# Will this change to a Trainium2 kernel pass its check?

The kernel runs 3 model parts in a row (fastc, vitl, phimoe) on the 8 cores of one Trainium2 chip. It is written with Tile and Bass and kept as a source tree under src/, which a build step joins into one file. The check builds it, runs it in the instruction-level simulator with the race detector on, and compares the outputs with a reference. The source before the change passes.

## The change

~~~diff
--- a/src/common/attention.py
+++ b/src/common/attention.py
@@ -5,6 +5,7 @@
 class Attention:
     def __init__(self, k, tag, heads, queries, keys, scale, mix, also):
         self.k, self.nc, self.f, self.also = k, k.nc, k.flags, also
+        self.dup = 2 // len(heads)
         self.heads, self.keys, self.scale, self.mix = heads, keys, scale, mix
         self.bufs = {n: k.tile(f"{tag}_{n}") for n in names_of(keys)}
         self.units = [(h, at) for at in range(0, queries, Q) for h in range(len(heads))]
@@ -59,7 +60,7 @@
             self.f.wait(self.nc.tensor, "attn_reduced", self.s_count - len(self.slots) + 1)
             for a in range(0, width, 512):
                 w = min(512, width - a)
-                mm = self.nc.tensor.matmul(slot[:, a : a + w], lhsT=q[0:D, at + qb * QB : at + qb * QB + QB], rhs=kk[0:D, start + a : start + a + w], start=True, stop=True)
+                mm = self.nc.tensor.matmul(slot[:, a : a + w], lhsT=q[:, at + qb * QB : at + qb * QB + QB], rhs=kk[:, start + a : start + a + w], start=True, stop=True)
             self.s_count = self.f.up("attn_scored", mm)
     def top(self, u, qb):
         nc, neg, part = self.nc, self.bufs["negmax"], self.bufs.get("part")
@@ -123,32 +124,34 @@
         o = self.o[:, 0 : 2 * (D + 1)].rearrange("p (b d) -> p b d", d=D + 1)
         self.f.up("attn_rec", nc.vector.reciprocal(rec[:, u % 2, :], o[:, :, D : D + 1].rearrange("p b o -> p (b o)")))
         self.f.wait(nc.vector, "attn_rec", u + 1)
-        wide = rec[:, u % 2, :].unsqueeze(2).to_broadcast([128, 2, D])
-        self.f.up("attn_norm", nc.vector.tensor_tensor(mixq[:, g % 2, :, h * D : h * D + D], o[:, :, 0:D], wide, OP.mult))
+        shape = [128, 2, self.dup, D]
+        wide = rec[:, u % 2, :].unsqueeze(2).unsqueeze(3).to_broadcast(shape)
+        out = mixq[:, g % 2, :, h * D : h * D + D * self.dup].rearrange("p b (e d) -> p b e d", d=D)
+        self.f.up("attn_norm", nc.vector.tensor_tensor(out, o[:, :, 0:D].unsqueeze(2).to_broadcast(shape), wide, OP.mult))
     def turn(self, u):
         if (u + 1) % len(self.heads):
             return
-        nc, g, w = self.nc, u // len(self.heads), D * len(self.heads)
+        nc, g = self.nc, u // len(self.heads)
         self.f.wait(nc.tensor, "attn_norm", u + 1)
         self.f.wait(nc.tensor, "attn_row", self.m_count)
         out = self.r[:, 256:384].bitcast(BF16)
         for qb in range(2):
-            mm = nc.tensor.transpose(out[0:w, qb * QB : qb * QB + QB], self.bufs["mixq"][:, g % 2, qb, :], self.k.tile("eye")[:])
+            mm = nc.tensor.transpose(out[:, qb * QB : qb * QB + QB], self.bufs["mixq"][:, g % 2, qb, :], self.k.tile("eye")[:])
         self.f.up("attn_turned", mm)
     def evac(self, u):
         if (u + 1) % len(self.heads):
             return
-        nc, g, w = self.nc, u // len(self.heads), D * len(self.heads)
-        self.f.wait(nc.vector, "attn_turned", g + 1)
+        nc, g = self.nc, u // len(self.heads)
+        self.f.wait(nc.scalar, "attn_turned", g + 1)
         _, at = self.units[u]
         out = self.r[:, 256:384].bitcast(BF16)
-        self.evacs = self.f.up("attn_evac", nc.vector.tensor_copy(self.mix(at), out[0:w, 0:Q]))
-def plan(tag, heads, units, keys, first, last):
+        self.evacs = self.f.up("attn_evac", nc.scalar.copy(self.mix(at), out[:, 0:Q]))
+def plan(tag, units, keys, first, last):
     shapes = dict(
         negmax=([128, 2 * units], BF16),
         part=([128, 2, 4], F32),
         prob=([128, 2, keys // 128, Q], BF16),
-        mixq=([128, 2, 2, D * heads], BF16),
+        mixq=([128, 2, 2, 2 * D], BF16),
         rec=([128, 2, 2], F32),
     )
     return [Buf(f"{tag}_{n}", *shapes[n], first, last) for n in names_of(keys)]
--- a/src/common/context.py
+++ b/src/common/context.py
@@ -1,11 +1,12 @@
 from src.common.arena import Arena
+from src.common.exchange import Exchange
 from src.common.flags import Flags
 from src.common.stream import Stream
 class Ctx:
     def __init__(self, tc, ins, outs, stack, bufs, stages):
         self.tc, self.nc, self.ins, self.outs = tc, tc.nc, ins, outs
         self.arena = Arena(tc, stack, bufs, stages)
-        self.flags, self.stream = Flags(tc), Stream(tc)
+        self.flags, self.stream, self.exchange = Flags(tc), Stream(tc), Exchange(tc)
         self.columns, self.act_set = {}, None
     def src(self, name):
         t = self.ins[name]
--- a/src/common/exchange.py
+++ b/src/common/exchange.py
@@ -1,11 +1,20 @@
+from contextlib import ExitStack
 from src.common.types import GROUPS
-def everywhere(k, out, src, pattern, tile):
-    return _broadcast(k, out, src, tile, repeat=pattern)
-def turn_over(k, out, src, pattern, tile):
-    return _broadcast(k, out, src, tile, rearrange=pattern)
-def _broadcast(k, out, src, tile, **how):
-    with k.tc.collective(replica_groups=GROUPS, shared_outs=[tile], sems=1) as cc:
-        (recv,) = cc.sems
-        inc = cc.remote_dma_broadcast_einops(out, src, remote_sem=recv, **how)
-        cc.wait_inc(recv, inc, acquire=[tile])
+class Exchange:
+    def __init__(self, tc):
+        self.tc, self.stack, self.cc, self.landing = tc, None, None, []
+    def open(self, *landing):
+        assert self.cc is None
+        self.stack, self.landing = ExitStack(), [t[:] for t in landing]
+        self.cc = self.stack.enter_context(self.tc.collective(replica_groups=GROUPS, shared_outs=self.landing, sems=1))
+    def everywhere(self, out, src, pattern):
+        return self.send([(out, src)], repeat=pattern)
+    def turn_over(self, pairs, pattern):
+        return self.send(pairs, rearrange=pattern)
+    def send(self, pairs, **how):
+        (recv,) = self.cc.sems
+        inc = sum(self.cc.remote_dma_broadcast_einops(out, src, remote_sem=recv, **how) for out, src in pairs)
+        self.cc.wait_inc(recv, inc, acquire=self.landing)
+        self.stack.close()
+        self.cc = None
 
--- a/src/common/gather.py
+++ b/src/common/gather.py
@@ -1,9 +1,7 @@
-from src.common.types import CORES, GROUPS
+from src.common.types import CORES
 def rows(k, pairs):
-    with k.tc.collective(replica_groups=GROUPS, shared_outs=[a[:] for _, a in pairs], sems=1) as cc:
-        (recv,) = cc.sems
-        inc = [cc.remote_dma_broadcast_einops(a[:], own, remote_sem=recv, repeat="R p f -> S p R f") for own, a in pairs]
-        cc.wait_inc(recv, sum(inc), acquire=[a[:] for _, a in pairs])
+    k.exchange.open(*[a for _, a in pairs])
+    k.exchange.send([(a[:], own) for own, a in pairs], repeat="R p f -> S p R f")
 def store(k, out, tile):
     k.nc.sync.dma_start(out=out.rearrange("(r p) f -> p r f", r=CORES), in_=tile[:])
 
--- a/src/fastc/attend.py
+++ b/src/fastc/attend.py
@@ -2,7 +2,6 @@
 from src.fastc import config as c
 def run(k):
     q, kk, v, nat = (k.tile(n) for n in ("q_aug", "k_aug", "v_ext", "mix_nat"))
-    k.nc.gpsimd.memset(nat[:], 0.0)
     mix = lambda at: nat[:, c.HALO + at : c.HALO + at + 256]
     Attention(k, "fa", [(q, kk, lambda b: v[:, b, :])], c.TOKENS, c.TOKENS, c.SCALE, mix, [v, nat]).run()
 
--- a/src/fastc/config.py
+++ b/src/fastc/config.py
@@ -12,15 +12,15 @@
 SCALE = 0.125
 W_F1UP = Weight("w_f1up", "fastc_w_f1up", D, HID, "cols", 4)
 W_F1DOWN = Weight("w_f1down", "fastc_w_f1down", HID, D, "rows", 4)
-W_O = Weight("w_o", "fastc_w_o", D, D, part=HEAD)
+W_O = Weight("w_o", "fastc_w_o", D, D)
 W_PW1 = Weight("w_pw1", "fastc_w_pw1", D, 2 * D)
 W_PW2 = Weight("w_pw2", "fastc_w_pw2", D, D)
 W_F2UP = Weight("w_f2up", "fastc_w_f2up", D, HID, "cols", 4)
 W_F2DOWN = Weight("w_f2down", "fastc_w_f2down", HID, D, "rows", 4)
 FFN1 = dict(tag="f1", gain="g_f1", bias="b_f1", up=W_F1UP, b_up="b_f1up", down=W_F1DOWN, b_down="b_f1down", n=WIN)
 FFN2 = dict(tag="f2", gain="g_f2", bias="b_f2", up=W_F2UP, b_up="b_f2up", down=W_F2DOWN, n=OUT)
-EARLY = [("g_f1", 4), ("b_f1", 4), ("b_f1up", 16), ("b_f1down", 4), ("g_a", 4), ("b_a", 4), ("b_qk", 1), ("b_o", 4), ("g_c", 4), ("b_c", 4), ("b_pw1", 8)]
-LATE = [("taps", 36), ("g_dw", 4), ("b_dw", 4), ("b_pw2", 4), ("g_f2", 4), ("b_f2", 4), ("b_f2up", 16)]
+EARLY = [("g_f1", 4), ("b_f1", 4), ("b_f1up", 16), ("b_f1down", 4), ("g_a", 4), ("b_a", 4), ("b_qk", 1)]
+LATE = [("b_o", 4), ("g_c", 4), ("b_c", 4), ("b_pw1", 8), ("taps", 36), ("g_dw", 4), ("b_dw", 4), ("b_pw2", 4), ("g_f2", 4), ("b_f2", 4), ("b_f2up", 16)]
 ALL8 = ("core_a", "core_b", "hbm")
 SHARDS = {
     "fastc_w_q": (None, ALL8),
--- a/src/fastc/load.py
+++ b/src/fastc/load.py
@@ -4,7 +4,7 @@
 from src.fastc import config as c
 def window(k):
     nc, x, tok = k.nc, k.src("fastc_x"), k.tile("x_tok")
-    pid = nc.sync.partition_id()
+    pid = nc.scalar.partition_id()
     b = c.FIRST_B - c.HALO
     low = nc.s_assert_within(pid * c.A - ((pid + 7) // 8) * c.HALO, 0, c.TOKENS - c.HALO)
     high = nc.s_assert_within(pid * c.B + (c.FIRST_B + c.B) - (pid // 7) * c.HALO, 0, c.TOKENS - c.HALO)
@@ -17,22 +17,22 @@
             (0, 4, 0, low),
             (84, 4, 1, high),
         )
-    ])
-def vectors(k):
+    ], nc.scalar)
+def vectors(k, group, names, engine):
     get = lambda n: [(0, 0, params.whole(k.src(f"fastc_{n}")))]
     row = lambda n, col: (0, col, k.src(f"fastc_{n}").rearrange("(o p) -> o p", o=1))
     special = {"b_qk": [row("b_q", 0), row("b_k", c.HEAD)], "taps": [(0, 0, k.src("fastc_taps").rearrange("j (c p) -> (j c) p", p=128))]}
-    for group, names in (("early", c.EARLY), ("late", c.LATE)):
-        params.load(k, group, names, {n: special[n] if n in special else get(n) for n, _ in names}, k.nc.scalar)
+    params.load(k, group, names, {n: special[n] if n in special else get(n) for n, _ in names}, engine)
 def rows(k):
     for tile, name in (("bv_row", "b_v"), ("b_row", "b_f2down"), ("g_out", "g_out"), ("b_out", "b_out")):
-        k.stream.load([k.tile(tile)], [(k.tile(tile)[:], k.src(f"fastc_{name}").partition_broadcast(128))], k.nc.scalar)
-def weights(k):
+        k.stream.load([k.tile(tile)], [(k.tile(tile)[:], k.src(f"fastc_{name}").partition_broadcast(128))])
+def early_weights(k):
     c.W_F1UP.load(k)
     c.W_F1DOWN.load(k)
     w = k.tile("w_qkv")
     parts = [(w[:, :, i * 64 : i * 64 + 64], k.src(f"fastc_w_{n}").rearrange("(c p) n -> p c n", p=128)) for i, n in enumerate("qkv")]
     k.stream.load([w], parts)
+def late_weights(k):
     for weight in (c.W_O, c.W_PW1, c.W_PW2, c.W_F2UP, c.W_F2DOWN):
         weight.load(k)
 def turn_window(k, ring):
--- a/src/fastc/mix.py
+++ b/src/fastc/mix.py
@@ -1,4 +1,3 @@
-from src.common import exchange
 from src.common.project import held_weights
 from src.common.types import OP
 from src.fastc import config as c
@@ -9,12 +8,13 @@
         cut = lambda start: nat[:, start : start + 8 * n].rearrange("p (r t) -> p r t", t=n)
         nc.vector.tensor_copy(win[:, :, at : at + n], cut(first))
         nc.vector.tensor_copy(win[:, :, at + n : at + n + h], cut(first + n)[:, :, 0:h])
-    exchange.turn_over(k, got[:], win[:], "R p S t -> S p R t", got[:])
+    pairs = [(got[0:64, 1:9, :], win[0:64, :, :]), (got[64:128, 0:8, :], win[64:128, :, :])]
+    k.exchange.turn_over(pairs, "R p S t -> S p R t")
 def project(k, x, out, ring):
     nc, got = k.nc, k.tile("mix_got")
     for m in range(c.CH):
         ps = ring.next()
-        first = held_weights(k, ps[:, 0 : c.WIN], c.W_O, lambda r: got[:, r, :], m * 128, m * 128 + 128)
+        first = held_weights(k, ps[:, 0 : c.WIN], c.W_O, lambda r: got[:, 2 * r + 1, :], m * 128, m * 128 + 128)
         m or k.stream.gate(first)
         nc.vector.scalar_tensor_tensor(out[:, m, :], ps[:, 0 : c.WIN], k.col("b_o", m), x[:, m, :], OP.add, OP.add)
 
--- a/src/fastc/plan.py
+++ b/src/fastc/plan.py
@@ -23,13 +23,13 @@
         Buf("qk", [P, 8, c.OWN], BF16, "qkv", "qkv"),
         Buf("qk_c", [P, 3, c.OWN], BF16, "qkv", "qkv"),
         Buf("qk_s", [P, 3, c.OWN], BF16, "qkv", "qkv"),
-        Buf("q_aug", [c.HEAD + 1, c.TOKENS], BF16, "qkv", "attn"),
-        Buf("k_aug", [c.HEAD + 1, c.TOKENS], BF16, "qkv", "attn"),
-        Buf("v_ext", [P, 10, c.HEAD + 1], BF16, "qkv", "attn"),
+        Buf("q_aug", [P, c.TOKENS], BF16, "f1", "attn"),
+        Buf("k_aug", [P, c.TOKENS], BF16, "f1", "attn"),
+        Buf("v_ext", [P, 10, c.HEAD + 1], BF16, "f1", "attn"),
         Buf("bv_row", [P, c.HEAD], BF16, "start", "qkv"),
-        Buf("mix_nat", [c.HEAD, 1408], BF16, "attn", "mix"),
-        Buf("mix_win", [c.HEAD, 8, c.WIN], BF16, "mix", "mix"),
-        Buf("mix_got", [c.HEAD, 8, c.WIN], BF16, "start", "mix"),
+        Buf("mix_nat", [P, 1408], BF16, "f1", "mix"),
+        Buf("mix_win", [P, 8, c.WIN], BF16, "mix", "mix"),
+        Buf("mix_got", [P, 9, c.WIN], BF16, "start", "mix"),
         Buf("h_c", wide(c.WIN), BF16, "conv", "conv"),
         Buf("gate", [P, c.WIN], F32, "conv", "conv"),
         Buf("glu", wide(c.WIN), BF16, "conv", "conv"),
@@ -46,17 +46,17 @@
         Buf("res_b", [P, c.D], F32, "leave", "leave"),
         Buf("res_a", [c.A, c.D], F32, "leave", "leave"),
         Buf("y0_b", [P, c.D], BF16, "leave", "v_mix"),
-        Buf("y0_a", [c.A, c.D], BF16, "leave", "v_in"),
-        Buf("y0_all_b", [P, 8, c.D], BF16, "v_in", "v_in"),
-        Buf("y0_all_a", [c.A, 8, c.D], BF16, "v_in", "v_in"),
+        Buf("y0_a", [c.A, c.D], BF16, "leave", "v_mix"),
+        Buf("y0_all_b", [P, 8, c.D], BF16, "leave", "v_mix"),
+        Buf("y0_all_a", [c.A, 8, c.D], BF16, "leave", "v_mix"),
         Buf("w_qkv", [P, c.CH, 192], BF16, "start", "qkv"),
     ]
     for w, last in ((c.W_F1UP, "f1"), (c.W_F1DOWN, "f1"), (c.W_O, "mix"), (c.W_PW1, "conv"), (c.W_PW2, "conv"), (c.W_F2UP, "f2"), (c.W_F2DOWN, "leave")):
-        out += weight_bufs(w, "start", last, BF16)
-    out += params.plan("early", c.EARLY, "start", "start", "conv") + params.plan("late", c.LATE, "start", "qkv", "f2")
+        out += weight_bufs(w, "start" if last == "f1" else "qkv", last, BF16)
+    out += params.plan("early", c.EARLY, "start", "start", "qkv") + params.plan("late", c.LATE, "start", "qkv", "f2")
     for tag, n, first, last in (("f1", c.WIN, "f1", "f1"), ("a", c.WIN, "qkv", "qkv"), ("c", c.WIN, "conv", "conv"), ("dw", c.OUT, "conv", "conv"), ("f2", c.OUT, "f2", "f2")):
         out += norm.plan(tag, c.CH, n, first, last)
-    out += attention.plan("fa", 1, c.TOKENS // 256, c.TOKENS, "attn", "attn")
+    out += attention.plan("fa", c.TOKENS // 256, c.TOKENS, "attn", "attn")
     for tag in ("rb", "ra"):
         out += norm.row_plan(tag, "leave", "leave")
     return out
--- a/src/fastc/qkv.py
+++ b/src/fastc/qkv.py
@@ -1,9 +1,16 @@
-from src.common import exchange, norm
+from src.common import norm
 from src.common.consts import swap_halves
 from src.common.project import held_rows, held_weights
 from src.common.types import ACT, OP, P
 from src.fastc import config as c
 CHUNKS = ((0, 3), (3, 6), (6, 8))
+def constants(k):
+    nc, q_aug, k_aug = k.nc, k.tile("q_aug"), k.tile("k_aug")
+    nc.gpsimd.memset(q_aug[c.HEAD :, :], 0.0)
+    nc.gpsimd.memset(k_aug[c.HEAD :, :], 0.0)
+    nc.gpsimd.memset(k_aug[c.HEAD : c.HEAD + 1, :], 1.0)
+    nc.gpsimd.memset(k.tile("v_ext")[:, :, c.HEAD : c.HEAD + 1], 1.0)
+    nc.gpsimd.memset(k.tile("mix_nat")[:], 0.0)
 def spread(k, x, bank):
     nc, own, al = k.nc, k.tile("h_own"), k.tile("h_all")
     cen, rstd = norm.feature_norm(k, "a", x, bank, k.tile("mean512"))
@@ -12,14 +19,12 @@
         nc.vector.tensor_tensor(own[:, :, at : at + n], cen[:, :, src : src + n], r, OP.mult)
     for i in range(c.CH):
         nc.vector.tensor_scalar(own[:, i, :], own[:, i, :], k.col("g_a", i), k.col("b_a", i), OP.mult, OP.add)
-    exchange.everywhere(k, al[:], own[:], "R p c t -> S p R c t", al[:])
+    k.exchange.everywhere(al[:], own[:], "R p c t -> S p R c t")
 def project(k, ring):
     nc, al, w = k.nc, k.tile("h_all"), k.tile("w_qkv")
     qk, qc, qs, table, swap = (k.tile(n) for n in ("qk", "qk_c", "qk_s", "cos_t", "swap"))
     q_aug, k_aug, v = k.tile("q_aug"), k.tile("k_aug"), k.tile("v_ext")
     swap_halves(k, swap, 32)
-    nc.gpsimd.memset(k_aug[c.HEAD : c.HEAD + 1, :], 1.0)
-    nc.gpsimd.memset(v[:, :, c.HEAD : c.HEAD + 1], 1.0)
     for lo, hi in CHUNKS:
         n = (hi - lo) * c.OWN
         view = lambda ps: ps[:, 0:n].rearrange("p (r t) -> p r t", t=c.OWN)
--- a/src/fastc/rope.py
+++ b/src/fastc/rope.py
@@ -3,7 +3,7 @@
 def load(k):
     nat = k.tile("cos_n")
     copies = [(nat[:, i, :, :], k.src(f"fastc_{n}").rearrange("(b p) d -> p b d", p=128)) for i, n in enumerate(("cos", "sin"))]
-    k.stream.load([nat], copies, k.nc.scalar)
+    k.stream.load([nat], copies)
 def make(k, ring):
     nc, nat, rep, table = k.nc, k.tile("cos_n"), k.tile("cos_r"), k.tile("cos_t")
     for g in range(4):
--- a/src/phimoe/leave.py
+++ b/src/phimoe/leave.py
@@ -1,4 +1,3 @@
-from src.common import exchange
 from src.common.types import F32, OP
 from src.phimoe import config as c
 def project(k, ring):
@@ -11,7 +10,8 @@
 def finish(k):
     nc, got, x, y = k.nc, k.tile("p_all"), k.tile("p_x")[:, 7, :], k.tile("y2")
     parts = nc.dram_tensor("p_parts", [8, c.OWN, c.D], F32)
-    exchange.everywhere(k, parts[:, :, :], k.tile("p_part")[:], "R p f -> S R p f", parts[:, :, :])
+    k.exchange.open(parts[:, :, :])
+    k.exchange.everywhere(parts[:, :, :], k.tile("p_part")[:], "R p f -> S R p f")
     for s in range(2):
         src = parts[:, :, :].rearrange("(h s) b n -> s b h n", s=2)[s]
         nc.sync.dma_start(got[s * c.OWN : s * c.OWN + c.OWN, :, :], src)
--- a/src/phimoe/plan.py
+++ b/src/phimoe/plan.py
@@ -10,7 +10,7 @@
         Buf("p_turn", [P, P], BF16, "v_leave", "p_in"),
         Buf("p_swap", [P, P], BF16, "v_leave", "v_leave"),
         Buf("p_mask", [c.ROWS, c.OWN], F32, "v_leave", "p_attn"),
-        Buf("p_x", [c.SEQS, 8, c.HALF], BF16, "v_leave", "p_out"),
+        Buf("p_x", [c.SEQS, 8, c.HALF], BF16, "v_down", "p_out"),
         Buf("p_xn", [c.SEQS, c.HALF], BF16, "p_in", "p_in"),
         Buf("p_pick32", [c.SEQS, c.OWN], F32, "v_up", "v_leave"),
         Buf("p_pick", [c.SEQS, c.OWN], BF16, "v_leave", "p_in"),
--- a/src/schedule.py
+++ b/src/schedule.py
@@ -40,15 +40,18 @@
     ar = k.arena
     low, high, one = Ring(ar, [0, 1, 2, 3]), Ring(ar, [4, 5, 6, 7]), Ring(ar, [7])
     f_load.window(k)
-    f_load.vectors(k)
+    f_load.vectors(k, "early", f_config.EARLY, k.nc.scalar)
+    f_load.early_weights(k)
+    f_rope.load(k)
     f_load.rows(k)
-    f_rope.load(k)
+    f_load.vectors(k, "late", f_config.LATE, k.nc.sync)
     f_conv.edges(k)
-    f_load.weights(k)
     consts.make(k)
     f_load.turn_window(k, low)
     turn(k, "early", low)
     ar.enter("f1")
+    k.exchange.open(k.tile("h_all"))
+    f_qkv.constants(k)
     hid = f_ffn.hidden(k, k.tile("x0"), f_config.FFN1, high, low, 2)
     f_ffn.down(k, k.tile("x0"), k.tile("x1"), f_config.FFN1, hid, high)
     ar.enter("qkv")
@@ -58,7 +61,9 @@
     f_conv.diagonals(k)
     f_qkv.project(k, low)
     ar.enter("attn")
+    f_load.late_weights(k)
     v_load.first(k)
+    k.exchange.open(k.tile("mix_got"))
     f_attend.run(k)
     ar.enter("mix")
     f_mix.send(k)
@@ -73,6 +78,8 @@
     ar.enter("f2")
     hid = f_ffn.hidden(k, k.tile("x3"), f_config.FFN2, high, low, 3)
     ar.enter("leave")
+    k.exchange.open(k.tile("vx_all"))
+    v_qkv.constants(k)
     f_leave.finish(k, k.tile("x3"), hid, high)
 def vitl(k):
     ar = k.arena
@@ -85,6 +92,7 @@
     v_qkv.project(k, low)
     ar.enter("v_attn")
     v_load.third(k)
+    k.exchange.open(k.tile("v_got"))
     v_attend.run(k)
     ar.enter("v_mix")
     v_mix.send(k)
--- a/src/vitl/mix.py
+++ b/src/vitl/mix.py
@@ -1,10 +1,10 @@
-from src.common import exchange, norm
+from src.common import norm
 from src.common.project import held_rows
 from src.common.types import BF16, OP
 from src.vitl import config as c
 def send(k):
     got = k.tile("v_got")
-    exchange.turn_over(k, got[:], k.tile("v_mix")[:], "R p (S t) -> S p R t", got[:])
+    k.exchange.turn_over([(got[:], k.tile("v_mix")[:])], "R p (S t) -> S p R t")
 def residual(k):
     res, y0 = k.tile("v_res"), k.tile("y0_b")
     for i in range(2):
--- a/src/vitl/plan.py
+++ b/src/vitl/plan.py
@@ -14,10 +14,10 @@
         Buf("vb_v", [P, P], F32, "mix", "v_in"),
         Buf("vx_n", [P, c.HALF], BF16, "v_in", "v_in"),
         Buf("vx_own", [P, c.IN, c.OWN], BF16, "v_in", "v_in"),
-        Buf("vx_all", [P, 8, c.IN, c.OWN], BF16, "v_in", "v_in"),
-        Buf("v_ext2", [P, 8, 2, c.HEAD + 1], BF16, "v_in", "v_attn"),
+        Buf("vx_all", [P, 8, c.IN, c.OWN], BF16, "leave", "v_in"),
+        Buf("v_ext2", [P, 8, 2, c.HEAD + 1], BF16, "leave", "v_attn"),
         Buf("v_mix", [P, c.TOKENS], BF16, "v_attn", "v_mix"),
-        Buf("v_got", [P, 8, c.OWN], BF16, "v_attn", "v_mix"),
+        Buf("v_got", [P, 8, c.OWN], BF16, "v_in", "v_mix"),
         Buf("v_res", [P, c.D], F32, "v_in", "v_down"),
         Buf("vo_row", [P, c.D], BF16, "attn", "v_mix"),
         Buf("vd_row", [P, c.D], BF16, "attn", "v_mix"),
@@ -25,12 +25,12 @@
         Buf("v_h", [P, c.CH, c.OWN], BF16, "v_mix", "v_up"),
         Buf("v_bup", [P, 32], F32, "v_up", "v_up"),
         Buf("v_hid", [P, 32, c.OWN], BF16, "v_up", "v_down"),
-        Buf("y1", [P, c.D], BF16, "v_down", "p_in"),
-        Buf("y1_all", [P, 8, c.D], BF16, "p_in", "p_in"),
+        Buf("y1", [P, c.D], BF16, "v_down", "p_out"),
+        Buf("y1_all", [P, 8, c.D], BF16, "v_down", "p_out"),
     ]
-    out += attention.plan("va", 2, 2 * c.TOKENS // 256, c.TOKENS, "v_attn", "v_attn")
+    out += attention.plan("va", 2 * c.TOKENS // 256, c.TOKENS, "v_attn", "v_attn")
     for h in range(2):
-        out += [Buf(f"v_q{h}", [c.HEAD + 1, c.TOKENS], BF16, "v_in", "v_attn"), Buf(f"v_k{h}", [c.HEAD + 1, c.TOKENS], BF16, "v_in", "v_attn")]
+        out += [Buf(f"v_{n}{h}", [P, c.TOKENS], BF16, "leave", "v_attn") for n in "qk"]
     out += weight_bufs(c.W_O, "attn", "v_mix", BF16)
     out += weight_bufs(c.W_UP, ["attn"] * 3 + ["conv"] * 5, "v_up", BF16)
     out += weight_bufs(c.W_DOWN, ["conv"] * 3 + ["v_attn"] * 5, "v_down", BF16)
--- a/src/vitl/qkv.py
+++ b/src/vitl/qkv.py
@@ -1,7 +1,14 @@
-from src.common import exchange, norm
+from src.common import norm
 from src.common.project import held_rows, held_weights
 from src.common.types import ACT, BF16, OP, P
 from src.vitl import config as c
+def constants(k):
+    nc = k.nc
+    nc.gpsimd.memset(k.tile("v_ext2")[:, :, :, c.HEAD : c.HEAD + 1], 1.0)
+    for h in range(2):
+        nc.gpsimd.memset(k.tile(f"v_q{h}")[c.HEAD :, :], 0.0)
+        nc.gpsimd.memset(k.tile(f"v_k{h}")[c.HEAD :, :], 0.0)
+        nc.gpsimd.memset(k.tile(f"v_k{h}")[c.HEAD : c.HEAD + 1, :], 1.0)
 def spread(k, ring):
     nc, xn, own, al = k.nc, k.tile("vx_n"), k.tile("vx_own"), k.tile("vx_all")
     y0 = k.tile("y0_b")
@@ -10,13 +17,10 @@
     for j in range(c.IN):
         nc.tensor.transpose(ps[:, j * 128 : j * 128 + 128], xn[:, j * 128 : j * 128 + 128], k.tile("eye")[:])
     nc.vector.tensor_copy(own[:].rearrange("p c t -> p (c t)"), ps[:, 0:512])
-    exchange.everywhere(k, al[:], own[:], "R p c t -> S p R c t", al[:])
+    k.exchange.everywhere(al[:], own[:], "R p c t -> S p R c t")
 def project(k, ring):
     nc, al, w, v = k.nc, k.tile("vx_all"), k.tile("vw_qkv"), k.tile("v_ext2")
     bias = k.tile("vb_qk")
-    for h in range(2):
-        nc.gpsimd.memset(v[:, :, h, c.HEAD : c.HEAD + 1], 1.0)
-        nc.gpsimd.memset(k.tile(f"v_k{h}")[c.HEAD : c.HEAD + 1, :], 1.0)
     for half in range(2):
         tokens = slice(half * 512, half * 512 + 512)
         for i, name in enumerate("qk"):
~~~

## Review

The change moves openings of collectives to earlier stages in src/schedule.py. In which order do stages, loads and exchanges stand in that file?

~~~text
$ cat -n src/schedule.py | sed -n '1,80p'
1	from contextlib import ExitStack
2	from src.common import consts
3	from src.common.arena import Ring
4	from src.common.context import Ctx
5	from src.common.params import turn
6	from src.common.tables import LOGS, SILU, switch
7	from src.fastc import attend as f_attend
8	from src.fastc import config as f_config
9	from src.fastc import conv as f_conv
10	from src.fastc import ffn as f_ffn
11	from src.fastc import leave as f_leave
12	from src.fastc import load as f_load
13	from src.fastc import mix as f_mix
14	from src.fastc import plan as f_plan
15	from src.fastc import qkv as f_qkv
16	from src.fastc import rope as f_rope
17	from src.phimoe import attend as p_attend
18	from src.phimoe import leave as p_leave
19	from src.phimoe import load as p_load
20	from src.phimoe import plan as p_plan
21	from src.phimoe import prepare as p_prepare
22	from src.phimoe import qkv as p_qkv
23	from src.vitl import attend as v_attend
24	from src.vitl import fold as v_fold
25	from src.vitl import leave as v_leave
26	from src.vitl import load as v_load
27	from src.vitl import mix as v_mix
28	from src.vitl import mlp as v_mlp
29	from src.vitl import plan as v_plan
30	from src.vitl import qkv as v_qkv
31	STAGES = ["start", "f1", "qkv", "attn", "mix", "conv", "f2", "leave", "v_in", "v_attn", "v_mix", "v_up", "v_down", "v_leave", "p_in", "p_attn", "p_out"]
32	def run(tc, ins, outs):
33	    with ExitStack() as stack:
34	        bufs = consts.plan("start", "p_out") + f_plan.bufs() + v_plan.bufs() + p_plan.bufs()
35	        k = Ctx(tc, ins, outs, stack, bufs, STAGES)
36	        fastc(k)
37	        vitl(k)
38	        phimoe(k)
39	def fastc(k):
40	    ar = k.arena
41	    low, high, one = Ring(ar, [0, 1, 2, 3]), Ring(ar, [4, 5, 6, 7]), Ring(ar, [7])
42	    f_load.window(k)
43	    f_load.vectors(k)
44	    f_load.rows(k)
45	    f_rope.load(k)
46	    f_conv.edges(k)
47	    f_load.weights(k)
48	    consts.make(k)
49	    f_load.turn_window(k, low)
50	    turn(k, "early", low)
51	    ar.enter("f1")
52	    hid = f_ffn.hidden(k, k.tile("x0"), f_config.FFN1, high, low, 2)
53	    f_ffn.down(k, k.tile("x0"), k.tile("x1"), f_config.FFN1, hid, high)
54	    ar.enter("qkv")
55	    f_qkv.spread(k, k.tile("x1"), high)
56	    turn(k, "late", low)
57	    f_rope.make(k, low)
58	    f_conv.diagonals(k)
59	    f_qkv.project(k, low)
60	    ar.enter("attn")
61	    v_load.first(k)
62	    f_attend.run(k)
63	    ar.enter("mix")
64	    f_mix.send(k)
65	    turn(k, "vitl", low)
66	    v_fold.run(k, high)
67	    f_mix.project(k, k.tile("x1"), k.tile("x2"), low)
68	    ar.enter("conv")
69	    f_conv.gated(k, k.tile("x2"), high, low)
70	    v_load.second(k)
71	    f_conv.taps(k, low)
72	    f_conv.project(k, k.tile("x2"), k.tile("x3"), high, low)
73	    ar.enter("f2")
74	    hid = f_ffn.hidden(k, k.tile("x3"), f_config.FFN2, high, low, 3)
75	    ar.enter("leave")
76	    f_leave.finish(k, k.tile("x3"), hid, high)
77	def vitl(k):
78	    ar = k.arena
79	    low, high, wide = Ring(ar, [0, 1, 2, 3]), Ring(ar, [4, 5, 6, 7]), Ring(ar, [6, 7])
80	    ar.enter("v_in")
~~~

The lines gave the stage order start, f1, qkv, attn, mix and onward, with the f_load calls of start among lines 42 to 49. How do the counters and waits of the attention loop in src/common/attention.py stand before the change?

~~~text
$ cat -n src/common/attention.py | sed -n '1,80p'
1	from src.common.arena import Buf
2	from src.common.types import ACT, AX, BF16, F32, OP
3	D, Q, QB = 64, 256, 128
4	NAMES = ["attn_" + n for n in ("scored", "reduced", "topped", "rowed", "row", "keyed", "exp", "mixed", "rec", "norm", "turned", "evac")]
5	class Attention:
6	    def __init__(self, k, tag, heads, queries, keys, scale, mix, also):
7	        self.k, self.nc, self.f, self.also = k, k.nc, k.flags, also
8	        self.heads, self.keys, self.scale, self.mix = heads, keys, scale, mix
9	        self.bufs = {n: k.tile(f"{tag}_{n}") for n in names_of(keys)}
10	        self.units = [(h, at) for at in range(0, queries, Q) for h in range(len(heads))]
11	        self.n_t = keys // 256
12	        one = keys % 1024 != 0
13	        self.pieces = [(a, min(512, keys - a)) for a in range(0, keys, 512)] if one else [(0, keys)]
14	        banks = [k.arena.banks(b, 1) for b in range(4)] if one else [k.arena.banks(b, 2) for b in (0, 2)]
15	        self.slots, self.t_ring = banks, [k.arena.banks(b) for b in (4, 5)]
16	        self.o, self.r = k.arena.banks(6), k.arena.banks(7)
17	        self.s_count = self.d_count = self.m_count = self.tr_count = self.evacs = 0
18	    def run(self):
19	        n, f = len(self.units), self.f
20	        f.enter(NAMES)
21	        done = {}
22	        with self.k.tc.tile_critical(name="attention", done=done):
23	            for s in range(-2, n + 3):
24	                self.step(s, n)
25	            tiles = [t for h in self.heads for t in h[:2]] + [*self.bufs.values(), *self.also]
26	            tiles += [self.k.tile("eye"), *self.slots, *self.t_ring, self.o, self.r]
27	            f.close(done, "attn_evac", tiles)
28	    def step(self, s, n):
29	        has = lambda u: 0 <= u < n
30	        t = lambda j: self.t(s, j) if has(s) else None
31	        if has(s + 2):
32	            self.scores(s + 2, 0)
33	        t(0)
34	        t(1)
35	        if has(s - 2):
36	            self.norm(s - 2)
37	            self.turn(s - 2)
38	        if has(s + 2):
39	            self.top(s + 2, 0)
40	        if has(s - 1):
41	            self.values(s - 1, 0)
42	        for j in range(2, self.n_t - 1):
43	            t(j)
44	        if has(s - 2):
45	            self.evac(s - 2)
46	        if has(s + 2):
47	            self.scores(s + 2, 1)
48	            self.top(s + 2, 1)
49	        if has(s + 1):
50	            self.row(s + 1)
51	        t(self.n_t - 1)
52	        if has(s - 1):
53	            self.values(s - 1, 1)
54	    def scores(self, u, qb):
55	        h, at = self.units[u]
56	        q, kk, _ = self.heads[h]
57	        for start, width in self.pieces:
58	            slot = self.slots[self.s_count % len(self.slots)]
59	            self.f.wait(self.nc.tensor, "attn_reduced", self.s_count - len(self.slots) + 1)
60	            for a in range(0, width, 512):
61	                w = min(512, width - a)
62	                mm = self.nc.tensor.matmul(slot[:, a : a + w], lhsT=q[0:D, at + qb * QB : at + qb * QB + QB], rhs=kk[0:D, start + a : start + a + w], start=True, stop=True)
63	            self.s_count = self.f.up("attn_scored", mm)
64	    def top(self, u, qb):
65	        nc, neg, part = self.nc, self.bufs["negmax"], self.bufs.get("part")
66	        col = neg[:, 2 * u + qb : 2 * u + qb + 1]
67	        many = len(self.pieces) > 1
68	        for i, (_, width) in enumerate(self.pieces):
69	            slot = self.slots[self.d_count % len(self.slots)]
70	            self.f.wait(nc.vector, "attn_scored", self.d_count + 1)
71	            out = part[:, qb, i : i + 1] if many else col
72	            red = nc.vector.tensor_reduce(out, slot[:, 0:width], AX.X, OP.max, negate=not many)
73	            self.d_count = self.f.up("attn_reduced", red)
74	        if many:
75	            self.f.wait(nc.vector, "attn_reduced", self.d_count)
76	            red = nc.vector.tensor_reduce(col, part[:, qb, 0 : len(self.pieces)], AX.X, OP.max, negate=True)
77	            self.f.up("attn_topped", red)
78	    def row(self, u):
79	        nc, (h, at) = self.nc, self.units[u]
80	        q = self.heads[h][0]
~~~

In attention.py scores read q rows 0 to 63 (line 62). Which waits order the rest of the attention loop, from row to the evacuation?

~~~text
$ cat -n src/common/attention.py | sed -n '80,156p'
80	        q = self.heads[h][0]
81	        if len(self.pieces) > 1:
82	            self.f.wait(nc.tensor, "attn_topped", 2 * u + 2)
83	        else:
84	            self.f.wait(nc.tensor, "attn_reduced", 2 * u + 2)
85	        self.f.wait(nc.tensor, "attn_evac", self.evacs)
86	        for qb in range(2):
87	            neg = self.bufs["negmax"][:, 2 * u + qb : 2 * u + qb + 1]
88	            mm = nc.tensor.matmul(self.r[0:1, qb * QB : qb * QB + QB], lhsT=neg, rhs=self.k.tile("eye")[:], start=True, stop=True)
89	        self.m_count = self.f.up("attn_rowed", mm)
90	        self.f.wait(nc.scalar, "attn_rowed", u + 1)
91	        self.f.up("attn_row", nc.scalar.copy(q[D : D + 1, at : at + Q], self.r[0:1, 0:Q]))
92	    def t(self, u, j):
93	        nc, (h, at) = self.nc, self.units[u]
94	        q, kk, _ = self.heads[h]
95	        count = u * self.n_t + j
96	        bank, prob = self.t_ring[count % 2], self.bufs["prob"]
97	        self.f.wait(nc.tensor, "attn_row", u + 1)
98	        self.f.wait(nc.tensor, "attn_exp", count - 1)
99	        for i in range(2):
100	            b = 2 * j + i
101	            mm = nc.tensor.matmul(bank[:, i * Q : i * Q + Q], lhsT=kk[:, b * 128 : b * 128 + 128], rhs=q[:, at : at + Q], start=True, stop=True)
102	        self.f.up("attn_keyed", mm)
103	        self.f.wait(nc.scalar, "attn_keyed", count + 1)
104	        self.f.wait(nc.scalar, "attn_mixed", 2 * (u - 1))
105	        out = prob[:, u % 2, 2 * j : 2 * j + 2, :]
106	        act = nc.scalar.activation(out, bank[:].rearrange("p (b q) -> p b q", q=Q), ACT.Exp, scale=self.scale)
107	        self.f.up("attn_exp", act)
108	    def values(self, u, qb):
109	        nc, (h, _) = self.nc, self.units[u]
110	        v, prob, blocks = self.heads[h][2], self.bufs["prob"], self.keys // 128
111	        self.f.wait(nc.tensor, "attn_exp", (u + 1) * self.n_t)
112	        self.f.wait(nc.tensor, "attn_norm", u)
113	        out = self.o[:, qb * (D + 1) : (qb + 1) * (D + 1)]
114	        for b in range(blocks):
115	            mm = nc.tensor.matmul(out, lhsT=prob[:, u % 2, b, qb * QB : qb * QB + QB], rhs=v(b), start=b == 0, stop=b == blocks - 1)
116	        self.f.up("attn_mixed", mm)
117	    def norm(self, u):
118	        nc, (h, _) = self.nc, self.units[u]
119	        g = u // len(self.heads)
120	        rec, mixq = self.bufs["rec"], self.bufs["mixq"]
121	        self.f.wait(nc.vector, "attn_mixed", 2 * u + 2)
122	        self.f.wait(nc.vector, "attn_turned", g - 1)
123	        o = self.o[:, 0 : 2 * (D + 1)].rearrange("p (b d) -> p b d", d=D + 1)
124	        self.f.up("attn_rec", nc.vector.reciprocal(rec[:, u % 2, :], o[:, :, D : D + 1].rearrange("p b o -> p (b o)")))
125	        self.f.wait(nc.vector, "attn_rec", u + 1)
126	        wide = rec[:, u % 2, :].unsqueeze(2).to_broadcast([128, 2, D])
127	        self.f.up("attn_norm", nc.vector.tensor_tensor(mixq[:, g % 2, :, h * D : h * D + D], o[:, :, 0:D], wide, OP.mult))
128	    def turn(self, u):
129	        if (u + 1) % len(self.heads):
130	            return
131	        nc, g, w = self.nc, u // len(self.heads), D * len(self.heads)
132	        self.f.wait(nc.tensor, "attn_norm", u + 1)
133	        self.f.wait(nc.tensor, "attn_row", self.m_count)
134	        out = self.r[:, 256:384].bitcast(BF16)
135	        for qb in range(2):
136	            mm = nc.tensor.transpose(out[0:w, qb * QB : qb * QB + QB], self.bufs["mixq"][:, g % 2, qb, :], self.k.tile("eye")[:])
137	        self.f.up("attn_turned", mm)
138	    def evac(self, u):
139	        if (u + 1) % len(self.heads):
140	            return
141	        nc, g, w = self.nc, u // len(self.heads), D * len(self.heads)
142	        self.f.wait(nc.vector, "attn_turned", g + 1)
143	        _, at = self.units[u]
144	        out = self.r[:, 256:384].bitcast(BF16)
145	        self.evacs = self.f.up("attn_evac", nc.vector.tensor_copy(self.mix(at), out[0:w, 0:Q]))
146	def plan(tag, heads, units, keys, first, last):
147	    shapes = dict(
148	        negmax=([128, 2 * units], BF16),
149	        part=([128, 2, 4], F32),
150	        prob=([128, 2, keys // 128, Q], BF16),
151	        mixq=([128, 2, 2, D * heads], BF16),
152	        rec=([128, 2, 2], F32),
153	    )
154	    return [Buf(f"{tag}_{n}", *shapes[n], first, last) for n in names_of(keys)]
155	def names_of(keys):
156	    return ["negmax", "prob", "mixq", "rec"] + ["part"] * (keys % 1024 != 0)
~~~

In attention.py every wait names an earlier count, and row 64 is written at line 91. The changed exchange asserts nothing is open. In which order do spreads, gathers and sends follow in schedule.py lines 77 to 119?

~~~text
$ cat -n src/schedule.py | sed -n '77,119p'
77	def vitl(k):
78	    ar = k.arena
79	    low, high, wide = Ring(ar, [0, 1, 2, 3]), Ring(ar, [4, 5, 6, 7]), Ring(ar, [6, 7])
80	    ar.enter("v_in")
81	    switch(k, LOGS)
82	    v_qkv.spread(k, low)
83	    f_leave.send(k)
84	    v_mix.residual(k)
85	    v_qkv.project(k, low)
86	    ar.enter("v_attn")
87	    v_load.third(k)
88	    v_attend.run(k)
89	    ar.enter("v_mix")
90	    v_mix.send(k)
91	    v_mix.project(k, low)
92	    v_mix.normed(k, high)
93	    ar.enter("v_up")
94	    p_load.run(k)
95	    switch(k, SILU)
96	    v_mlp.up(k, low)
97	    ar.enter("v_down")
98	    switch(k, LOGS)
99	    v_mlp.down(k, wide)
100	    ar.enter("v_leave")
101	    v_leave.next_layer(k)
102	def phimoe(k):
103	    ar = k.arena
104	    low, high = Ring(ar, [0, 1, 2, 3]), Ring(ar, [4, 5, 6, 7])
105	    turn(k, "phimoe", low)
106	    p_prepare.keys(k, high)
107	    p_prepare.rotation(k)
108	    p_prepare.mask(k)
109	    ar.enter("p_in")
110	    v_leave.send(k)
111	    p_qkv.normed(k, low)
112	    p_qkv.project(k, low)
113	    ar.enter("p_attn")
114	    p_attend.scores(k, low)
115	    p_attend.softmax(k)
116	    p_attend.mix(k, low)
117	    ar.enter("p_out")
118	    p_leave.project(k, high)
119	    p_leave.finish(k)
~~~

Lines 77 to 119 show no exchange between the opening of v_got and its send. In attention.py evac moves to Scalar, while turn (lines 132, 133) waits attn_norm and attn_row and names no attn_evac count. Where does docs/ speak of the race detector?

~~~text
$ grep -rnE 'race detect|happens.before|vector clock|race_detect|[Dd]ata race' docs
(library or docs, not printed)
~~~

Is there any wait on attn_evac in src/ other than line 85, and where is Attention used?

~~~text
$ grep -rnE 'attn_evac|evacs|Attention\(|TOKENS =|HEAD =|CORES =|OWN =' src
src/vitl/config.py:2:D, HALF, HID, HEAD = 1024, 512, 4096, 64
src/vitl/config.py:4:TOKENS, OWN = 1024, 128
src/vitl/config.py:12:W_DOWN = Weight("vw_down", "vitl_w_down", HID, D, "rows", 8)
src/vitl/attend.py:6:    Attention(k, "va", heads, c.TOKENS, c.TOKENS, c.SCALE, lambda at: mix[:, at : at + 256], [v, mix]).run()
src/common/attention.py:17:        self.s_count = self.d_count = self.m_count = self.tr_count = self.evacs = 0
src/common/attention.py:27:            f.close(done, "attn_evac", tiles)
src/common/attention.py:85:        self.f.wait(nc.tensor, "attn_evac", self.evacs)
src/common/attention.py:145:        self.evacs = self.f.up("attn_evac", nc.vector.tensor_copy(self.mix(at), out[0:w, 0:Q]))
src/common/types.py:10:CORES = 8
src/fastc/config.py:2:D, HID, HEADS, HEAD = 512, 2048, 8, 64
src/fastc/config.py:6:OWN = A + B
src/fastc/config.py:14:W_F1DOWN = Weight("w_f1down", "fastc_w_f1down", HID, D, "rows", 4)
src/fastc/config.py:19:W_F2DOWN = Weight("w_f2down", "fastc_w_f2down", HID, D, "rows", 4)
src/fastc/attend.py:7:    Attention(k, "fa", [(q, kk, lambda b: v[:, b, :])], c.TOKENS, c.TOKENS, c.SCALE, mix, [v, nat]).run()
~~~

The grep over src/ shows line 85 as the one wait on attn_evac, and fastc/attend.py passes one head. The change moves b_o, g_c, b_c and b_pw1 from the early to the late vectors. Where does src/fastc/conv.py use those columns?

~~~text
$ cat -n src/fastc/conv.py | sed -n '1,54p'
1	import numpy as np
2	from concourse import bass
3	from src.common import norm
4	from src.common.project import held_weights
5	from src.common.tables import SILU, switch
6	from src.common.types import ACT, OP
7	from src.fastc import config as c
8	def edges(k):
9	    flags = np.ones((8, 2), np.float32)
10	    flags[0, 0] = flags[7, 1] = 0.0
11	    table = k.nc.inline_tensor(flags, name="edge_flags")
12	    pid = k.nc.sync.partition_id()
13	    row = table[bass.ds(pid, 1), :].rearrange("o e -> (o e)").partition_broadcast(128)
14	    k.stream.load([k.tile("edge")], [(k.tile("edge")[:], row)])
15	def diagonals(k):
16	    diag, eye = k.tile("tap_diag"), k.tile("eye")
17	    for i in range(c.TAPS * c.CH):
18	        k.nc.gpsimd.tensor_scalar(diag[:, i, :], eye[:], k.col("taps", i), 0.5, OP.mult, OP.mult)
19	def gated(k, x, bank, ring):
20	    nc, h, glu = k.nc, k.tile("h_c"), k.tile("glu")
21	    cen, rstd = norm.feature_norm(k, "c", x, bank, k.tile("mean512"))
22	    switch(k, SILU)
23	    norm.apply_features(k, cen, rstd[:], h, "g_c", "b_c")
24	    n, half, gate = c.WIN, k.tile("half_b"), k.tile("gate")
25	    for m in range(c.CH):
26	        ps = ring.next()
27	        a, g = ps[:, 0:n], ps[:, n : 2 * n]
28	        held_weights(k, g, c.W_PW1, lambda j: h[:, j, :], c.D + m * 128, c.D + m * 128 + 128)
29	        held_weights(k, a, c.W_PW1, lambda j: h[:, j, :], m * 128, m * 128 + 128)
30	        nc.vector.tensor_scalar(half[:, m : m + 1], k.col("b_pw1", c.CH + m), 0.5, None, OP.mult)
31	        nc.scalar.activation(gate[:], g, ACT.Tanh, scale=0.5, bias=half[:, m : m + 1])
32	        nc.vector.tensor_scalar(gate[:], gate[:], 1.0, None, OP.add)
33	        nc.vector.scalar_tensor_tensor(glu[:, m, :], a, k.col("b_pw1", m), gate[:], OP.add, OP.mult)
34	    edge, e = k.tile("edge"), c.HALO
35	    for i, at in ((0, 0), (1, n - e)):
36	        nc.vector.tensor_scalar(glu[:, :, at : at + e], glu[:, :, at : at + e], edge[:, i : i + 1], None, OP.mult)
37	def taps(k, ring):
38	    nc, diag, glu, conv = k.nc, k.tile("tap_diag"), k.tile("glu"), k.tile("conv")
39	    for m in range(c.CH):
40	        ps = ring.next()
41	        for j in range(c.TAPS):
42	            nc.tensor.matmul(ps[:, 0 : c.OUT], lhsT=diag[:, j * c.CH + m, :], rhs=glu[:, m, j : j + c.OUT], start=j == 0, stop=j == c.TAPS - 1)
43	        nc.scalar.copy(conv[:, m, :], ps[:, 0 : c.OUT])
44	def project(k, x, out, bank, ring):
45	    nc, act, conv = k.nc, k.tile("act"), k.tile("conv")
46	    cen, rstd = norm.feature_norm(k, "dw", conv, bank, k.tile("mean512"))
47	    switch(k, SILU)
48	    for m in range(c.CH):
49	        nc.vector.tensor_tensor(conv[:, m, :], cen[:, m, :], rstd[:], OP.mult)
50	        nc.scalar.activation(act[:, m, :], conv[:, m, :], ACT.Silu, scale=k.col("g_dw", m), bias=k.col("b_dw", m))
51	    for m in range(c.CH):
52	        ps = ring.next()
53	        held_weights(k, ps[:, 0 : c.OUT], c.W_PW2, lambda j: act[:, j, :], m * 128, m * 128 + 128)
54	        nc.vector.scalar_tensor_tensor(out[:, m, :], ps[:, 0 : c.OUT], k.col("b_pw2", m), x[:, m, c.HALO : c.HALO + c.OUT], OP.add, OP.add)
~~~

Conv reads moved columns after the late turn. Docs grep pointed to memories/02-psum.md lines 189 and 206. What order does the detector demand on one PSUM bank?

~~~text
$ cat -n docs/trainium-docs/memories/02-psum.md | sed -n '180,225p'
(library or docs, not printed)
~~~

The bank page says unordered accesses by two engines in one bank and quadrant are reported. Line 10 of attention.py derives the unit list from the token count. What is TOKENS in src/fastc/config.py, and hence how many units run?

~~~text
$ cat -n src/fastc/config.py | sed -n '1,32p'
1	from src.common.stream import Weight
2	D, HID, HEADS, HEAD = 512, 2048, 8, 64
3	CH = D // 128
4	TOKENS, A, B, HALO, TAPS = 1280, 32, 128, 4, 9
5	FIRST_B = 8 * A
6	OWN = A + B
7	WIN_A, WIN_B = A + 2 * HALO, B + 2 * HALO
8	WIN = WIN_A + WIN_B
9	B0 = WIN_A
10	OUT = WIN - 2 * HALO
11	HALF = WIN // 2
12	SCALE = 0.125
13	W_F1UP = Weight("w_f1up", "fastc_w_f1up", D, HID, "cols", 4)
14	W_F1DOWN = Weight("w_f1down", "fastc_w_f1down", HID, D, "rows", 4)
15	W_O = Weight("w_o", "fastc_w_o", D, D, part=HEAD)
16	W_PW1 = Weight("w_pw1", "fastc_w_pw1", D, 2 * D)
17	W_PW2 = Weight("w_pw2", "fastc_w_pw2", D, D)
18	W_F2UP = Weight("w_f2up", "fastc_w_f2up", D, HID, "cols", 4)
19	W_F2DOWN = Weight("w_f2down", "fastc_w_f2down", HID, D, "rows", 4)
20	FFN1 = dict(tag="f1", gain="g_f1", bias="b_f1", up=W_F1UP, b_up="b_f1up", down=W_F1DOWN, b_down="b_f1down", n=WIN)
21	FFN2 = dict(tag="f2", gain="g_f2", bias="b_f2", up=W_F2UP, b_up="b_f2up", down=W_F2DOWN, n=OUT)
22	EARLY = [("g_f1", 4), ("b_f1", 4), ("b_f1up", 16), ("b_f1down", 4), ("g_a", 4), ("b_a", 4), ("b_qk", 1), ("b_o", 4), ("g_c", 4), ("b_c", 4), ("b_pw1", 8)]
23	LATE = [("taps", 36), ("g_dw", 4), ("b_dw", 4), ("b_pw2", 4), ("g_f2", 4), ("b_f2", 4), ("b_f2up", 16)]
24	ALL8 = ("core_a", "core_b", "hbm")
25	SHARDS = {
26	    "fastc_w_q": (None, ALL8),
27	    "fastc_w_k": (None, ALL8),
28	    "fastc_w_v": (None, ALL8),
29	    "fastc_b_q": (ALL8,),
30	    "fastc_b_k": (ALL8,),
31	    "fastc_b_v": (ALL8,),
32	}
~~~

TOKENS is 1280, so five units of 256 run with n_t 5. The change lets the y0_all tiles begin at leave. Does src/fastc/leave.py open an exchange in finish?

~~~text
$ cat -n src/fastc/leave.py | sed -n '1,25p'
1	from src.common import gather, norm
2	from src.common.project import held_rows
3	from src.common.types import OP
4	from src.fastc import config as c
5	PARTS = (("b", c.B0, c.B), ("a", 0, c.A))
6	def finish(k, x, hid, rings):
7	    nc = k.nc
8	    for part, at, n in PARTS:
9	        res, y0 = k.tile(f"res_{part}"), k.tile(f"y0_{part}")
10	        turned = rings.next()
11	        for m in range(c.CH):
12	            nc.tensor.transpose(turned[0:n, m * 128 : m * 128 + 128], x[:, m, at : at + n], k.tile("eye32")[:])
13	        nc.vector.scalar_tensor_tensor(res[:], k.tile("b_row")[0:n, :], 0.5, turned[0:n, :], OP.mult, OP.add)
14	        ps = rings.next()
15	        held_rows(k, ps[0:n, :], lambda j: hid[:, j, at : at + n], lambda j: c.W_F2DOWN.at(k, j, 0, c.D), 16)
16	        nc.vector.scalar_tensor_tensor(res[:], ps[0:n, :], 0.5, res[:], OP.mult, OP.add)
17	        stats = norm.row_stats(k, f"r{part}", res[:], k.tile("eps5"))
18	        norm.row_apply(k, res[:], res[:], stats)
19	        nc.vector.tensor_tensor(res[:], res[:], k.tile("g_out")[0:n, :], OP.mult)
20	        nc.vector.tensor_tensor(y0[:], res[:], k.tile("b_out")[0:n, :], OP.add)
21	def send(k):
22	    gather.rows(k, [(k.tile(f"y0_{p}")[:], k.tile(f"y0_all_{p}")) for p in "ba"])
23	    out = k.outs[0]
24	    gather.store(k, out[0 : c.FIRST_B, :], k.tile("y0_all_a"))
25	    gather.store(k, out[c.FIRST_B :, :], k.tile("y0_all_b"))
~~~

fastc leave.finish opens no exchange. Lines 85, 122, 132 and 133 of attention.py give turn no count from the moved evacuation in the last units. Memory stays open, and so does whether Tile adds synchronisation inside tile_critical. Does the check report the unordered Scalar read and TensorE write of bank 7?

## Verdict

1. The change moves evac from Vector to Scalar. turn still waits attn_norm and attn_row (attention.py 132, 133); the one attn_evac wait in src/ is in row (85).
2. Before: norm(u) followed evac(u-1) on Vector, so attn_norm u+1 told TensorE that bank 7 columns 256 to 384 had been read.
3. Now fastc has one head, 1280/256 = 5 units and n_t = 5. Evac(2) is in step 4 after exp(4,3), the 24th attn_exp; t(4,4) waits 24-1 = 23. In step 5 turn(3) waits attn_norm 4, which comes from values(3) and attn_exp 20. Row and t run out after unit 4. Nothing read orders evac(2) before turn(3), nor evac(3) before turn(4).
4. Earlier units are covered: t(u+2,1) waits exp(u+1,4), behind evac(u-1). Vitl is covered: values(7) waits exp 32, behind evac(5).
5. The columns of row 64 of q that scores(u) reads are still zero then: row(u) writes them after waiting for the reductions of unit u (81 to 91).
6. Early openings meet no second exchange (schedule.py 51 to 92, fastc/leave.py 6 to 20). Moved columns are read in mix and conv, after the late turn.
7. Open: the arena sum, Tile inside critical sections. The risk that weighs most is step 3: the detector likely reports the PSUM bank conflict.

Forecast: data race.

## The check

~~~text
tile_stack_fastc_vitl_phimoe.py: 41 modules, 1380 lines
E   concourse.bass_interp.WorkerRaceCondition: Worker process crashed during simulation: 1 (exit code 1), 2 (exit code 1), 3 (exit code 1), 4 (exit code 1), 5 (exit code 1), 6 (exit code 1), 7 (exit code 1), 8 (exit code 1)
E   Worker 1 raised bass_rust.PsumBankConflict: PSUM bank conflict (core 0): PE WRITE(bank7x1dt_float32_872) and the earlier Activation READ(bank7x1dt_float32_872) both use PSUM bank 7, partitions 0-31, and nothing orders them: the earlier instruction is Activation instruction #76 and engine PE is only synchronized with Activation instructions through #74. Two engines may not access one 2048-byte PSUM bank within the same 32-partition quadrant at the same time, reads included and whether or not their bytes overlap (here partitions 0-127 on Activation and 0-127 on PE): the bank is one single-ported RAM per partition and the hardware does not arbitrate. On trn2 the NEFF runs to completion and NRT reports TRAINIUM_NC_ERROR_TYPE_PSUM_COLLISION (NRT_EXEC_COMPLETED_WITH_ERR, code 1004), a colliding read can return corrupted data and a colliding Activation or DVE write is mostly dropped; measured for every pairing of a PE write, an Activation read or write and a DVE read or write in one block, clean across quadrants and across banks. Order the two with a semaphore wait, or put them on diffe
E   Prior Instruction I-1261 : ACT TensorCopy wait:S[attn_turned]>=3 out=[dt.bfloat16@mix_nat_308_set+516:[[1408, 128], [1, 256]]] in=[dt.bfloat16@bank7x1dt_float32_872_set+512:[[1024, 128], [1, 256]]]  update:S[attn_evac]++1 layer=timed_kernel
E   Current Instruction I-1283 :  PE Matmult wait:S[attn_norm]>=4 out=[dt.bfloat16@bank7x1dt_float32_872_set+512:[[1024, 128], [1, 128]]] in=[dt.bfloat16@eye_273_set:[[128, 128], [1, 128]], dt.bfloat16@fa_mixq_862_set+256:[[512, 128], [1, 128]]] start_tensor_calc=True stop_tensor_calc=True is_transpose=True tile_size=(128, 128) tile_position=(0, 0)  layer=timed_kernel
E   Prior READ AP: PhysicalAccessPattern(ap=[[1024, 128], [1, 256]], offset=512, dtype=dt.bfloat16, dynamic_ap_info=None, memref='bank7x1dt_float32_872', memsetref='bank7x1dt_float32_872_set', shape_register=None, bass_ap=None)
E   Current WRITE AP: PhysicalAccessPattern(ap=[[1024, 128], [1, 128]], offset=512, dtype=dt.bfloat16, dynamic_ap_info=None, memref='bank7x1dt_float32_872', memsetref='bank7x1dt_float32_872_set', shape_register=None, bass_ap=None)
E   Prior Instruction Traceback:
E     File "test_sim_stack_fastc_vitl_phimoe.py", line 1161, in test_tile_stack_fastc_vitl_phimoe
E       _rtest()
E     File "test_sim_stack_fastc_vitl_phimoe.py", line 867, in test_tile_stack_fastc_vitl_phimoe
E       _ret = tile_stack_fastc_vitl_phimoe_kernel(tc, ins, outs)
E     File "src/main.py:8, in tile_stack_fastc_vitl_phimoe_kernel
E       schedule__run(tc, ins, outs)
E     File "src/schedule.py:36, in schedule__run
E       schedule__fastc(k)
E     File "src/schedule.py:67, in schedule__fastc
E       fastc_attend__run(k)
E     File "src/fastc/attend.py:6, in fastc_attend__run
E       common_attention__Attention(k, "fa", [(q, kk, lambda b: v[:, b, :])], fastc_config__TOKENS, fastc_config__TOKENS, fastc_config__SCALE, mix, [v, nat]).run()
E     File "src/common/attention.py:25, in run
E       self.step(s, n)
E     File "src/common/attention.py:46, in step
E       self.evac(s - 2)
E     File "src/common/attention.py:148, in evac
E       self.evacs = self.f.up("attn_evac", nc.scalar.copy(self.mix(at), out[:, 0:common_attention__Q]))
E   Current Instruction Traceback:
E     File "test_sim_stack_fastc_vitl_phimoe.py", line 1161, in test_tile_stack_fastc_vitl_phimoe
E       _rtest()
E     File "test_sim_stack_fastc_vitl_phimoe.py", line 867, in test_tile_stack_fastc_vitl_phimoe
E       _ret = tile_stack_fastc_vitl_phimoe_kernel(tc, ins, outs)
E     File "src/main.py:8, in tile_stack_fastc_vitl_phimoe_kernel
E       schedule__run(tc, ins, outs)
E     File "src/schedule.py:36, in schedule__run
E       schedule__fastc(k)
E     File "src/schedule.py:67, in schedule__fastc
E       fastc_attend__run(k)
E     File "src/fastc/attend.py:6, in fastc_attend__run
E       common_attention__Attention(k, "fa", [(q, kk, lambda b: v[:, b, :])], fastc_config__TOKENS, fastc_config__TOKENS, fastc_config__SCALE, mix, [v, nat]).run()
E     File "src/common/attention.py:25, in run
E       self.step(s, n)
...
E       self.turn(s - 2)
E     File "src/common/attention.py:139, in turn
E       mm = nc.tensor.transpose(out[:, qb * common_attention__QB : qb * common_attention__QB + common_attention__QB], self.bufs["mixq"][:, g % 2, qb, :], self.k.tile("eye")[:])
E   (The other workers' errors are in this exception's `raised`, and on stderr.)
1 failed
~~~

## Finding the cause

The check printed PsumBankConflict on bank 7: the PE transpose of turn, waiting attn_norm 4, against the Activation copy of evac, waiting attn_turned 3, with PE synchronised through Activation instruction 74 and the copy numbered 76. Does one wait in turn on the evacuation count order the two, and does the rest of the changed kernel then pass?

The message names the PE transpose of turn (attention.py line 139) and the earlier Activation copy of evac (line 148), both in bank 7. The copy waits attn_turned 3, so it is evac(2) in step 4; the transpose waits attn_norm 4, so it is turn(3) in step 5. The change moved evac from nc.vector.tensor_copy to nc.scalar.copy. On Vector, norm(3) stood behind evac(2), so attn_norm 4 carried the order. On Scalar nothing does: t(4,4) waits attn_exp 23 while evac(2) follows the 24th exp, and row, which holds the one wait on attn_evac, has no unit left after step 3 of five units. The same gap separates evac(3) from turn(4).

~~~diff
--- a/src/common/attention.py
+++ b/src/common/attention.py
@@ -134,6 +134,7 @@
         nc, g = self.nc, u // len(self.heads)
         self.f.wait(nc.tensor, "attn_norm", u + 1)
         self.f.wait(nc.tensor, "attn_row", self.m_count)
+        self.f.wait(nc.tensor, "attn_evac", self.evacs)
         out = self.r[:, 256:384].bitcast(BF16)
         for qb in range(2):
             mm = nc.tensor.transpose(out[:, qb * QB : qb * QB + QB], self.bufs["mixq"][:, g % 2, qb, :], self.k.tile("eye")[:])
~~~

The wait puts turn behind the latest evacuation traced before it, so the bank 7 conflict should go. Every wait still names a count raised earlier in the trace, so no cycle is expected in the section. The kernel likely passes; the outputs and later stages have not been run.

~~~text
tile_stack_fastc_vitl_phimoe.py: 41 modules, 1381 lines
Relative error of output 0 in the simulator: 3.958e-03
Relative error of output 1 in the simulator: 4.674e-03
Relative error of output 2 in the simulator: 5.657e-03
1 passed
~~~

## Why

In src/common/attention.py the change moves evac's copy out of bank 7 from Vector to Scalar, while turn, whose PE transpose writes that bank, still waits on attn_norm and attn_row. Before, norm(3) followed evac(2) on Vector, so attn_norm 4 also covered that copy. In fastc row, which waits on attn_evac, has no unit left after step 3, and t(4,4) waits on attn_exp 23 while evac(2) follows the 24th exp. The check raised PsumBankConflict on turn(3) and evac(2); adding only a wait on attn_evac in turn made the changed kernel pass.

In these runs fastc's turn(3) held where one of its waits covered evac(2), attn_norm with the copy on Vector or attn_evac with it on Scalar, and failed with the copy on Scalar and no such wait.

Read before the verdict: src/schedule.py:1-80, src/common/attention.py:1-80, src/common/attention.py:80-156, src/schedule.py:77-119, src/fastc/conv.py:1-54, docs/trainium-docs/memories/02-psum.md:180-225, src/fastc/config.py:1-32, src/fastc/leave.py:1-25.
